# Will this change to a Trainium2 kernel pass its check?

The kernel runs 3 model parts in a row (gpt2xl, stablelm, starcoder3) on the 8 cores of one Trainium2 chip. It is written with Tile and Bass and kept as a source tree under src/, which a build step joins into one file. The check builds it, runs it in the instruction-level simulator with the race detector on, and compares the outputs with a reference. The source before the change passes.

## The change

~~~diff
--- a/src/common/arena.py
+++ b/src/common/arena.py
@@ -1,19 +1,13 @@
 from src.common.core import BF16
 LIMIT = 207 * 1024
 ALIGN = 32
-ORDERS = (
-    lambda size, born, dies: -size,
-    lambda size, born, dies: -size * (dies - born + 1),
-    lambda size, born, dies: (born - dies, -size),
-    lambda size, born, dies: (born, -size),
-)
 def size_of(dtype):
     return 2 if dtype == BF16 else 4
-def place(wanted, order):
+def place(wanted, free, order):
     offset, placed = {}, []
     for name, (size, born, dies) in sorted(wanted.items(), key=lambda kv: (order(*kv[1]), kv[0])):
         at = 0
-        for lo, hi in sorted((o, o + s) for o, s, b, d in placed if not (d < born or b > dies)):
+        for lo, hi in sorted((o, o + s) for o, s, b, d in placed if not (free(d, born) or free(dies, b))):
             if at + size <= lo:
                 break
             at = max(at, hi)
@@ -23,17 +17,31 @@
 class Arena:
     def __init__(self, pool, steps, buffers):
         self.pool, self.buffers = pool, buffers
-        when = {s: i for i, s in enumerate(steps)}
-        self.wanted = wanted = {n: (-(-size // ALIGN) * ALIGN, when[born], when[dies]) for n, (size, born, dies) in buffers.items()}
-        self.offset, self.top = min((place(wanted, order) for order in ORDERS), key=lambda plan: plan[1])
+        past = {}
+        def look(step):
+            if step not in past:
+                past[step] = set(steps[step]).union(*(look(p) for p in steps[step]))
+            return past[step]
+        for step in steps:
+            look(step)
+        self.free = free = lambda dies, born: dies in past[born]
+        count = {s: len(p) for s, p in past.items()}
+        self.wanted = wanted = {n: (-(-size // ALIGN) * ALIGN, born, dies) for n, (size, born, dies) in buffers.items()}
+        orders = (
+            lambda size, born, dies: -size,
+            lambda size, born, dies: -size * (count[dies] - count[born] + 3),
+            lambda size, born, dies: (count[born] - count[dies], -size),
+            lambda size, born, dies: (count[born], -size),
+        )
+        self.offset, self.top = min((place(wanted, free, order) for order in orders), key=lambda plan: plan[1])
         assert self.top <= LIMIT, f"SBUF: {self.top} bytes wanted, {LIMIT} there"
     def before(self, step):
-        born = [(self.offset[n], self.wanted[n]) for n, b in self.buffers.items() if b[1] == step]
+        born = [(self.offset[n], self.wanted[n][0]) for n, b in self.buffers.items() if b[1] == step]
         needs = set()
         for n, (size, _, dies) in self.wanted.items():
             at = self.offset[n]
-            if any(dies < b and at < o + s and o < at + size for o, (s, b, _) in born):
-                needs.add(self.buffers[n][2])
+            if self.free(dies, step) and any(at < o + s and o < at + size for o, s in born):
+                needs.add(dies)
         return needs
     def tile(self, name, shape, dtype):
         size = size_of(dtype)
--- a/src/common/exchange.py
+++ b/src/common/exchange.py
@@ -1,7 +1,7 @@
 from src.common.core import CORES, P
 from src.common.weave import Gap
 GROUP = [list(range(CORES))]
-LATENCY, BYTES_PER_NS = 2500, 170
+LATENCY, BYTES_PER_NS = 3000, 150
 class Link:
     def __init__(self, core, outs, sems):
         self.core, self.used = core, 0
--- a/src/common/softmax.py
+++ b/src/common/softmax.py
@@ -3,10 +3,10 @@
     nc = core.nc
     nc.vector.tensor_reduce(negmax, scores, AXIS.X, ALU.max, negate=True)
     nc.scalar.activation(p, scores, ACT.Exp, bias=negmax, scale=1.0, accum_out=total)
-def turn_weights(core, group, p, rows, blocks, width, out):
+def turn_weights(core, group, p, rows, blocks, width, out, on_act=False):
     nc = core.nc
     t = core.ps(group, [P, 8, P], BF16)
     for j in range(blocks):
         nc.tensor.transpose(t[0:width, j, 0:rows], p[:, j * width : (j + 1) * width], core.consts.ident[0:rows, 0:rows])
-    nc.vector.tensor_copy(out=out[0:width, 0:blocks, 0:rows], in_=t[0:width, 0:blocks, 0:rows])
+    (nc.scalar.copy if on_act else nc.vector.tensor_copy)(out[0:width, 0:blocks, 0:rows], t[0:width, 0:blocks, 0:rows])
 
--- a/src/gpt2xl/attention.py
+++ b/src/gpt2xl/attention.py
@@ -30,7 +30,7 @@
         h, sm = self.h, self.sm
         weights(self.core, scores(self.core, self.i, h), P, self.n, self.p[:, 0 : self.n], sm[:, h : h + 1], sm[:, 4 + h : 5 + h])
     def turn(self):
-        turn_weights(self.core, "turn", self.p, P, self.i + 1, P, self.pt)
+        turn_weights(self.core, "turn", self.p, P, self.i + 1, P, self.pt, on_act=self.h == 1)
     def mix(self, out):
         at, v = slice(self.h * DH, (self.h + 1) * DH), self.core.sb("v")
         for j in range(self.i + 1):
@@ -73,5 +73,6 @@
         yield Work(u.pe_ns())
         yield Gap(u.wait_ns())
     mixT = core.sb(f"mixT_{c.name}")
+    yield Gap(1500)
     yield core.link.scatter(core.sb(f"got_{c.name}")[:], mixT[:].rearrange("p s j t -> p s (j t)"))
 
--- a/src/gpt2xl/loads.py
+++ b/src/gpt2xl/loads.py
@@ -12,11 +12,11 @@
     tok = np.concatenate([np.stack([c.first + r * c.own + np.arange(c.own) for r in range(8)]) for c in (B, A)], axis=1)
     table = core.nc.inline_tensor(tok.astype(np.float32), name="token_numbers")
     ktok, qtok = core.sb("ktok", [96, 768], F32), core.sb("qtok", [96, 1], F32)
-    core.nc.scalar.dma_start(out=qtok[:], in_=table[core.own(1), :].rearrange("o t -> t o"))
-    core.nc.scalar.dma_start(out=ktok[:], in_=table[:, :].flatten().unsqueeze(0).to_broadcast([96, 768]))
+    core.nc.sync.dma_start(out=qtok[:], in_=table[core.own(1), :].rearrange("o t -> t o"))
+    core.nc.sync.dma_start(out=ktok[:], in_=table[:, :].flatten().unsqueeze(0).to_broadcast([96, 768]))
 def parity(core):
     table = core.nc.inline_tensor(np.array([[float((r + h) % 2 == 0) for h in range(2) for _ in range(DH)] for r in range(8)], np.float32), name="parity")
-    core.nc.scalar.dma_start(out=core.sb("parity", [P, 1], F32)[:], in_=table[core.own(1), :].rearrange("o t -> t o"))
+    core.nc.sync.dma_start(out=core.sb("parity", [P, 1], F32)[:], in_=table[core.own(1), :].rearrange("o t -> t o"))
 def own_rows(core):
     nc, x = core.nc, core.sb("x_own", [96, DP])
     src = core.ins[LAYER + "x"]
@@ -30,7 +30,7 @@
     return {k[len(LAYER):]: a for k, a in core.ins.items() if k.startswith(LAYER)}
 def first_vectors(core):
     v = given(core)
-    core.vec["g1"] = Vectors(core, "g1", [(n, KT, split(v[n], P)) for n in ("g_a", "b_a")], core.nc.scalar)
+    core.vec["g1"] = Vectors(core, "g1", [(n, KT, split(v[n], P)) for n in ("g_a", "b_a")], core.nc.sync)
 def head_vectors(core):
     v = given(core)
     q, k, val = (v[f"b_{n}"][core.own(HW)] for n in "qkv")
@@ -39,7 +39,7 @@
         ("qk0", 1, [(0, 0, q[0:P])]), ("qk1", 1, [(0, 0, q[P:HW]), (0, DH, k[P:HW])]), ("qk2", 1, [(0, 0, k[0:P])]),
         ("qk24", 1, [(0, 0, shared["q"]), (0, DH, shared["k"])]),
         ("v", 2, split(val, P) + [(1, DH, val[P:HW])]), ("v24", 1, [(0, 0, shared["v"])]), ("b_o", KT, split(v["b_o"], P)),
-    ], core.nc.scalar)
+    ], core.nc.sync)
 def mlp_vectors(core):
     v = given(core)
     core.vec["g2"] = Vectors(core, "g2", [(n, FT if n == "b_up" else KT, split(v[n], P)) for n in ("g_m", "b_m", "b_up", "b_down")], core.nc.sync)
@@ -54,8 +54,10 @@
     tiles_in(load, wqk[:, :, HW : HW + DH], k[:, P:HW])
     tiles_in(load, wqk[:, :, HW + DH : 2 * HW], k[:, 0:P])
     tiles_in(load, wv[:], w["v"][:, core.own(HW)])
+def head24(core):
+    load, w24 = lambda out, in_: core.nc.sync.dma_start(out=out, in_=in_), core.sb("w24")
     for i, n in enumerate("qkv"):
-        tiles_in(load, w24[:, :, i * DH : (i + 1) * DH], w[n][:, HEADS * 8 * DH : D])
+        tiles_in(load, w24[:, :, i * DH : (i + 1) * DH], core.ins[f"{LAYER}w_{n}"][:, HEADS * 8 * DH : D])
 def outputs(core):
     nc, load = core.nc, lambda out, in_: core.nc.sync.dma_start(out=out, in_=in_)
     wo, src = core.sb("wo", [P, KT, DP]), core.ins[LAYER + "w_o"]
--- a/src/gpt2xl/mlp.py
+++ b/src/gpt2xl/mlp.py
@@ -1,6 +1,7 @@
 from src.common.core import ACT, ALU, F32, P
 from src.common.gemm import gemm
 from src.common.norm import norm
+from src.common.weave import Gap
 from src.gpt2xl.config import EPS, FT, KT, LAST, frows
 from src.gpt2xl.qkv import tokens_of
 def norm2(core, c):
@@ -30,5 +31,6 @@
         else:
             core.nc.vector.tensor_copy(out=to[:, :, m, :], in_=src)
     yield from gemm(core, c.banks, KT, FT, c.n, lambda m, k: w[0 : frows(k), k, m * P : (m + 1) * P], lambda k: hid[0 : frows(k), k, :], evacuate)
+    yield Gap(700)
     yield core.link.scatter(core.sb(f"slots_{c.name}")[:], y[:])
 
--- a/src/gpt2xl/norm1.py
+++ b/src/gpt2xl/norm1.py
@@ -19,6 +19,7 @@
     for i in range(2):
         normalise(core, x[:, i, :], xn[:, i, :], core.sb(f"ln1_st{i}", [P, D // STATS + 1, 6], F32), P)
     g.turn()
+    yield Gap(9000)
     for first in range(0, KT, 4):
         ps = core.ps("turn", [P, 4, A.n], x.dtype)
         for k in range(first, min(KT, first + 4)):
@@ -29,6 +30,8 @@
             else:
                 nc.vector.tensor_scalar(h[:, k, :], ps[:, k - first, :], g.col("g_a", k), g.col("b_a", k), ALU.mult, ALU.add)
         yield Work(8 * product(P))
+        yield Gap(800)
+    core.vec["gh"].turn()
 def own_rows(core):
     nc, g, x, xn, tmp = core.nc, core.vec["g1"], core.sb("x_own"), core.sb("xn", [OWN, DP]), core.sb("ln1_tmp", [P, 8, OWN], F32)
     nc.gpsimd.memset(xn[:, D:DP], 0.0)
@@ -38,12 +41,12 @@
         nc.vector.tensor_tensor(tmp[:, 0:n, :], ps, g.wide("g_a", n, first, OWN), ALU.mult)
         for c in (B, A):
             nc.vector.tensor_tensor(own[c][:, first : first + n, :], tmp[:, 0:n, c.at : c.at + c.own], g.wide("b_a", n, first, c.own), ALU.add)
-    yield Gap(4000)
+    yield Gap(4500)
     turn_blocks(core, "turn", KT, lambda k: xn[:, k * P : (k + 1) * P], OWN, P, evacuate)
     yield Work(KT * product(OWN))
+    yield Gap(2500)
     core.link.gather(core.sb("h1_b")[:], own[B][:].rearrange("p k t -> p (k t)"))
 def residual(core):
-    core.vec["gh"].turn()
     nc, g, x, res = core.nc, core.vec["gh"], core.sb("x_own"), core.sb("xres", [P, KT, OWN], F32)
     def evacuate(first, n, ps):
         nc.vector.tensor_tensor(res[:, first : first + n, :], ps, g.wide("b_o", n, first, OWN), ALU.add)
--- a/src/gpt2xl/plan.py
+++ b/src/gpt2xl/plan.py
@@ -1,6 +1,6 @@
 from src.gpt2xl.config import A, B, DP, F, FT, HW, KT, T
 BUFFERS = {
-    "g1_rows": (256, "start", "ln1"), "g1": (4 * 26, "ln1", "own"), "gh_rows": (256, "start", "own"), "gh": (4 * 20, "own", "attn_b"),
+    "g1_rows": (256, "start", "ln1"), "g1": (4 * 26, "ln1", "own"), "gh_rows": (256, "start", "ln1"), "gh": (4 * 20, "ln1", "attn_b"),
     "g2_rows": (256, "start", "o_a"), "g2": (4 * 46, "o_a", "y0_b"), "qscale": (4, "start", "qkv_b"), "parity": (4, "start", "attn_b"),
     "wqk": (KT * 2 * HW * 2, "start", "qkv_b"), "wv": (KT * HW * 2, "start", "qkv_b"), "w24": (KT * HW * 2, "start", "h24"),
     "wo": (KT * DP * 2, "start", "o_b"), "wup": (KT * F * 2, "start", "up_b"), "wdn": (FT * DP * 2, "start", "down_b"),
@@ -15,7 +15,7 @@
     "h1_b": (KT * B.n * 2, "start", "qkv_b"), "k24": (T * 2, "start", "mix24"), "v24": (8 * 64 * 2, "start", "mix24"),
     "got_a": (8 * 2 * A.own * 2, "start", "o_a"), "got_b": (8 * 2 * B.own * 2, "start", "o_b"),
     "h2_a": (KT * A.n * 2, "start", "up_a"), "slots_a": (KT * A.n * 2, "start", "y0_a"),
-    "h2_b": (KT * B.n * 2, "link2", "up_b"), "slots_b": (KT * B.n * 2, "link2", "y0_b"),
+    "h2_b": (KT * B.n * 2, "link2", "up_b"), "slots_b": (KT * B.n * 2, "link3", "y0_b"),
 }
 for i in range(3):
     BUFFERS |= {f"ln1_st{i}": (5 * 6 * 4, "start", "own")}
--- a/src/schedule.py
+++ b/src/schedule.py
@@ -25,19 +25,24 @@
     "gemm": (0, 1), "gemm_b": (2, 3), "score": (4, 5), "turn": (6,), "mix": (7,), "long": (4, 5, 6),
 }
 EPSILONS = (1e-05, 1e-06)
-STEPS = (
-    "start", "ln1", "own", "qkv_a", "h24", "attn_a", "qkv_b", "mix24", "ld_sgu", "o_a", "up_a", "down_a", "attn_b", "link2", "y0_a", "s_in", "o_b", "rows_a",
-    "ld_sdn", "s_up", "ld_cqkv", "s_down", "up_b", "ld_ckv", "s_out", "c_in", "rows_s", "ld_co", "c_keys", "c_qkv", "down_b", "c_attn", "y0_b", "rows_b", "end",
-)
+STEPS = {
+    "start": (), "ln1": ("start",), "own": ("ln1",), "qkv_a": ("ln1",), "h24": ("own",), "attn_a": ("qkv_a",), "qkv_b": ("h24",), "mix24": ("qkv_b",),
+    "attn_b": ("qkv_b", "attn_a"), "ld_sgu": ("mix24", "attn_a"), "o_a": ("attn_a", "mix24"), "up_a": ("o_a",), "down_a": ("up_a",),
+    "link2": ("down_a", "attn_b"), "y0_a": ("link2",), "rows_a": ("y0_a",), "o_b": ("link2",), "up_b": ("o_b", "s_up"), "down_b": ("up_b", "link3"),
+    "y0_b": ("down_b",), "rows_b": ("y0_b",), "s_in": ("y0_a",), "s_up": ("s_in", "ld_sgu"), "ld_sdn": ("o_b",), "s_down": ("s_up", "ld_sdn"),
+    "link3": ("s_down", "o_b", "rows_a"), "s_out": ("link3",), "rows_s": ("s_out",), "ld_cqkv": ("s_up", "o_b"), "ld_ckv": ("s_down",), "ld_co": ("s_down",),
+    "c_in": ("s_out",), "c_keys": ("ld_ckv",), "c_qkv": ("c_in", "ld_cqkv"), "c_attn": ("c_qkv", "c_keys"), "end": ("c_attn", "ld_co"),
+}
 def start(core):
     core.consts = Consts(core, EPSILONS)
+    core.nc.scalar.preload_act_table_set(ROOT_SET)
     loads.own_rows(core)
     loads.first_vectors(core)
-    core.nc.scalar.preload_act_table_set(ROOT_SET)
+    loads.heads(core)
     loads.head_vectors(core)
+    loads.head24(core)
     loads.own_tokens(core)
     loads.parity(core)
-    loads.heads(core)
     loads.outputs(core)
     loads.mlp_vectors(core)
     loads.mlp(core)
@@ -50,12 +55,16 @@
     ], 7)
 def second_link(core):
     core.link.close()
-    dram = {"y0_a": (A.n, D), "y0_b": (B.n, D), "y1": (256, 2048), "y2": (24, 3072)}
-    core.dram = {n: core.nc.dram_tensor(n + "_all", list(s), BF16) for n, s in dram.items()}
+    core.dram = {n: core.nc.dram_tensor(n + "_all", list(s), BF16) for n, s in {"y0_a": (A.n, D), "y0_b": (B.n, D), "y1": (256, 2048), "y2": (24, 3072)}.items()}
     core.link = Link(core, [
-        core.sb("h2_b", [P, 8, KT * B.own])[:], core.sb("slots_b", [P, 8, KT * B.own])[:], core.sb("s_h", [P, 8, 512])[:], core.sb("s_slots", [P, 8, 512])[:],
-        core.sb("c_got", [P, 8, 96])[:], core.sb("c_slots", [P, 8, 84])[:], core.sb("c_mixall", [P, 8, 72])[:], *(t[:, :] for t in core.dram.values()),
-    ], 11)
+        core.sb("h2_b", [P, 8, KT * B.own])[:], core.sb("s_h", [P, 8, 512])[:], core.sb("s_slots", [P, 8, 512])[:], core.dram["y0_a"][:, :],
+    ], 4)
+def third_link(core):
+    core.link.close()
+    core.link = Link(core, [
+        core.sb("slots_b", [P, 8, KT * B.own])[:], core.sb("c_got", [P, 8, 96])[:], core.sb("c_slots", [P, 8, 84])[:], core.sb("c_mixall", [P, 8, 72])[:],
+        *(core.dram[n][:, :] for n in ("y0_b", "y1", "y2")),
+    ], 7)
 def wait(step):
     yield Wait(step)
 def main_line(core):
@@ -80,6 +89,9 @@
     yield from step("s_up", s_mlp.gate_up)
     yield Wait("ld_sdn")
     yield from step("s_down", s_mlp.down)
+    yield Wait("o_b")
+    yield Wait("rows_a")
+    yield from step("link3", third_link)
     yield from step("s_out", s_output.finish)
     w.spawn("rows_s", step("rows_s", s_output.rows_out))
     yield from step("c_in", c_qkv.rope, c_norm.norm_in)
@@ -103,6 +115,7 @@
     yield Wait("link2")
     yield from step("o_b", b(oproj.project), b(mlp.norm2))
     yield from step("up_b", b(mlp.up))
+    yield Wait("link3")
     yield from step("down_b", b(mlp.down))
     yield from step("y0_b", b(output.finish))
     yield from step("rows_b", b(output.rows_out))
--- a/src/stablelm/mlp.py
+++ b/src/stablelm/mlp.py
@@ -1,5 +1,6 @@
 from src.common.core import ACT, ALU, F32, P
 from src.common.gemm import gemm
+from src.common.weave import Gap
 from src.stablelm.config import FT, KT, OWN, OWNERS, TOKENS, frows
 def gate_up(core):
     nc, wg, wu = core.nc, core.sb("s_wg"), core.sb("s_wu")
@@ -28,5 +29,6 @@
         src = ps.rearrange("p (s t) -> p s t", t=OWN)
         (nc.scalar.copy if m % 2 else nc.vector.tensor_copy)(to[:, 0:OWNERS, m, :], src)
     yield from gemm(core, "gemm", KT, FT, TOKENS, lambda m, k: w[0 : frows(k), k, m * P : (m + 1) * P], lambda k: hid[0 : frows(k), k, :], evacuate)
+    yield Gap(700)
     yield core.link.scatter(core.sb("s_slots")[:], y[:])
 
--- a/src/starcoder3/plan.py
+++ b/src/starcoder3/plan.py
@@ -6,10 +6,10 @@
     "c_wqkv": (ROWS * TILES * 128 * 2, "ld_cqkv", "c_qkv"), "c_wo": (KT * 384 * 2, "ld_co", "end"),
     "c_k": (PAIRS * BLOCKS * 128 * 2, "ld_ckv", "c_keys"), "c_v": (PAIRS * BLOCKS * 128 * 2, "ld_ckv", "end"), "c_kT": (PAIRS * KT_COLS * 2, "c_keys", "end"),
     "c_x": (WIDE * 4, "c_in", "c_in"), "c_c": (WIDE * 4, "c_in", "c_in"), "c_sq": (WIDE * 4, "c_in", "c_in"), "c_st": (3 * OWN * 4, "c_in", "c_in"),
-    "c_hx": (2 * WIDE * 2, "c_in", "c_qkv"), "c_got": (2 * WIDE * 2, "link2", "end"), "c_slots": (8 * TILES * SEQS * 2, "link2", "c_attn"),
+    "c_hx": (2 * WIDE * 2, "c_in", "c_qkv"), "c_got": (2 * WIDE * 2, "link3", "end"), "c_slots": (8 * TILES * SEQS * 2, "link3", "c_attn"),
     "c_part": (8 * TILES * SEQS * 2, "c_qkv", "c_attn"), "c_qkv32": (TILES * SEQS * 4, "c_attn", "c_attn"),
     "c_q": (PAIRS * 32 * 2, "c_keys", "c_attn"), "c_vT": (PAIRS * 2, "c_attn", "c_attn"), "c_vn": (PAIRS * 128 * 2, "c_attn", "end"),
-    "c_mix": (72 * 2, "c_attn", "end"), "c_mixall": (8 * 72 * 2, "link2", "end"),
+    "c_mix": (72 * 2, "c_attn", "end"), "c_mixall": (8 * 72 * 2, "link3", "end"),
     "c_y": (ROWS * 24 * 4, "end", "end"), "c_yT": (ROWS * 24 * 2, "end", "end"), "c_rows": (384 * 2, "end", "end"),
 }
 for i in range(2):
~~~

## Review

The diff replaces the linear STEPS list in src/schedule.py with a dependency graph and splits the second link in two. The question for this look, taken from those hunks: which Wait, spawn and step calls really order the steps?

~~~text
$ cat -n src/schedule.py | sed -n '1,80p'
1	from src.common.arena import Arena
2	from src.common.banks import Banks
3	from src.common.consts import BUFFERS as CONST_BUFFERS
4	from src.common.consts import Consts
5	from src.common.core import BF16, P, Core
6	from src.common.exchange import Link
7	from src.common.norm import ROOT_SET
8	from src.common.weave import Gap, Wait, Weave
9	from src.gpt2xl import attention, head24, loads, mlp, norm1, oproj, output, qkv
10	from src.gpt2xl.config import A, B, D, DH, KT, OWN
11	from src.gpt2xl.plan import BUFFERS as GPT2XL_BUFFERS
12	from src.stablelm import loads as s_loads
13	from src.stablelm import mlp as s_mlp
14	from src.stablelm import norm as s_norm
15	from src.stablelm import output as s_output
16	from src.stablelm.plan import BUFFERS as STABLELM_BUFFERS
17	from src.starcoder3 import attention as c_attention
18	from src.starcoder3 import keys as c_keys
19	from src.starcoder3 import loads as c_loads
20	from src.starcoder3 import norm as c_norm
21	from src.starcoder3 import output as c_output
22	from src.starcoder3 import qkv as c_qkv
23	from src.starcoder3.plan import BUFFERS as STARCODER3_BUFFERS
24	BANKS = {
25	    "gemm": (0, 1), "gemm_b": (2, 3), "score": (4, 5), "turn": (6,), "mix": (7,), "long": (4, 5, 6),
26	}
27	EPSILONS = (1e-05, 1e-06)
28	STEPS = (
29	    "start", "ln1", "own", "qkv_a", "h24", "attn_a", "qkv_b", "mix24", "ld_sgu", "o_a", "up_a", "down_a", "attn_b", "link2", "y0_a", "s_in", "o_b", "rows_a",
30	    "ld_sdn", "s_up", "ld_cqkv", "s_down", "up_b", "ld_ckv", "s_out", "c_in", "rows_s", "ld_co", "c_keys", "c_qkv", "down_b", "c_attn", "y0_b", "rows_b", "end",
31	)
32	def start(core):
33	    core.consts = Consts(core, EPSILONS)
34	    loads.own_rows(core)
35	    loads.first_vectors(core)
36	    core.nc.scalar.preload_act_table_set(ROOT_SET)
37	    loads.head_vectors(core)
38	    loads.own_tokens(core)
39	    loads.parity(core)
40	    loads.heads(core)
41	    loads.outputs(core)
42	    loads.mlp_vectors(core)
43	    loads.mlp(core)
44	    s_loads.vectors(core)
45	    c_loads.vectors(core)
46	    core.link = Link(core, [
47	        core.sb("h1_b", [P, 8, KT * B.own])[:], core.sb("k24", [DH, 8, OWN])[:], core.sb("v24", [OWN, 8, DH])[:],
48	        core.sb("got_a", [P, 8, 2 * A.own])[:], core.sb("got_b", [P, 8, 2 * B.own])[:],
49	        core.sb("h2_a", [P, 8, KT * A.own])[:], core.sb("slots_a", [P, 8, KT * A.own])[:],
50	    ], 7)
51	def second_link(core):
52	    core.link.close()
53	    dram = {"y0_a": (A.n, D), "y0_b": (B.n, D), "y1": (256, 2048), "y2": (24, 3072)}
54	    core.dram = {n: core.nc.dram_tensor(n + "_all", list(s), BF16) for n, s in dram.items()}
55	    core.link = Link(core, [
56	        core.sb("h2_b", [P, 8, KT * B.own])[:], core.sb("slots_b", [P, 8, KT * B.own])[:], core.sb("s_h", [P, 8, 512])[:], core.sb("s_slots", [P, 8, 512])[:],
57	        core.sb("c_got", [P, 8, 96])[:], core.sb("c_slots", [P, 8, 84])[:], core.sb("c_mixall", [P, 8, 72])[:], *(t[:, :] for t in core.dram.values()),
58	    ], 11)
59	def wait(step):
60	    yield Wait(step)
61	def main_line(core):
62	    w = core.weave
63	    step = lambda name, *stages: w.step(name, *((lambda s=s: s(core)) for s in stages))
64	    a = lambda stage: lambda core: stage(core, A)
65	    yield from step("ln1", norm1.chunk_a)
66	    w.spawn("b", chunk_b(core))
67	    yield from step("qkv_a", a(qkv.queries_keys), a(qkv.values))
68	    yield from step("attn_a", a(attention.attention))
69	    yield Wait("mix24")
70	    core.vec["g2"].turn()
71	    yield from step("o_a", a(oproj.project), a(mlp.norm2))
72	    yield from step("up_a", a(mlp.up))
73	    yield from step("down_a", a(mlp.down))
74	    yield Wait("attn_b")
75	    yield from step("link2", second_link)
76	    yield from step("y0_a", a(output.finish))
77	    w.spawn("rows_a", step("rows_a", a(output.rows_out)))
78	    yield from step("s_in", s_norm.norm_in)
79	    yield Wait("ld_sgu")
80	    yield from step("s_up", s_mlp.gate_up)
~~~

Lines 61-80 show the main line from ln1 to s_up; chunk b is spawned after ln1 and the old STEPS order was one linear list. This look asks what the remainder of src/schedule.py shows: the rest of the main line, chunk b's order, the loader lines that carry ld_sgu, ld_sdn, ld_cqkv, ld_ckv and ld_co, and the end step.

~~~text
$ cat -n src/schedule.py | sed -n '80,150p'
80	    yield from step("s_up", s_mlp.gate_up)
81	    yield Wait("ld_sdn")
82	    yield from step("s_down", s_mlp.down)
83	    yield from step("s_out", s_output.finish)
84	    w.spawn("rows_s", step("rows_s", s_output.rows_out))
85	    yield from step("c_in", c_qkv.rope, c_norm.norm_in)
86	    yield Wait("ld_cqkv")
87	    yield from step("c_qkv", c_qkv.project)
88	    yield Wait("c_keys")
89	    yield from step("c_attn", c_qkv.turn, c_attention.attend)
90	    yield Wait("ld_co")
91	    yield from step("end", c_output.project)
92	def chunk_b(core):
93	    w = core.weave
94	    step = lambda name, *stages: w.step(name, *((lambda s=s: s(core)) for s in stages))
95	    b = lambda stage: lambda core: stage(core, B)
96	    yield from step("own", norm1.own_rows, norm1.residual)
97	    yield from step("h24", head24.project, head24.mask)
98	    yield Gap(6000)
99	    yield from step("qkv_b", b(qkv.queries_keys), b(qkv.values))
100	    w.spawn("attn_b", step("attn_b", lambda core: wait("attn_a"), b(attention.attention)), first=True)
101	    yield from step("mix24", head24.attend)
102	    yield Wait("attn_b")
103	    yield Wait("link2")
104	    yield from step("o_b", b(oproj.project), b(mlp.norm2))
105	    yield from step("up_b", b(mlp.up))
106	    yield from step("down_b", b(mlp.down))
107	    yield from step("y0_b", b(output.finish))
108	    yield from step("rows_b", b(output.rows_out))
109	def late_loads(core):
110	    step = lambda name, *stages: core.weave.step(name, *((lambda s=s: s(core)) for s in stages))
111	    yield from step("ld_sgu", s_loads.gate_up)
112	    yield from step("ld_sdn", s_loads.down)
113	    yield from step("ld_cqkv", c_loads.projections)
114	    yield from step("ld_ckv", c_loads.cache)
115	    core.weave.spawn("keys", step("c_keys", c_keys.turn_keys))
116	    yield from step("ld_co", c_loads.output)
117	def run(tc, ins, outs):
118	    core = Core(tc, ins, outs)
119	    with tc.sbuf_pool(name="arena", bufs=1) as sb, tc.psum_pool(name="banks", bufs=1) as ps, tc.manual_schedule():
120	        core.arena = Arena(sb, STEPS, {**CONST_BUFFERS, **GPT2XL_BUFFERS, **STABLELM_BUFFERS, **STARCODER3_BUFFERS})
121	        core.banks = Banks(ps, BANKS)
122	        core.weave = w = Weave(core.arena)
123	        start(core)
124	        w.done.add("start")
125	        w.spawn("loads", late_loads(core))
126	        w.spawn("main", main_line(core))
127	        w.run()
128	        core.link.close()
~~~

Lines 80-128 show chunk b from own to rows_b, the late loads in five steps, and an Arena handed to Weave. The new graph gives up_b an edge from s_up, though chunk_b holds no Wait("s_up"). The question, from the Weave import at line 8: does Weave take waits from the arena's graph, and how do spawn, step, Wait and Gap order instructions?

~~~text
$ cat -n src/common/weave.py | sed -n '1,80p'
1	NS_PER_COLUMN = 1 / 1.95
2	LEAST_NS = 38
3	class Work(float):
4	    pass
5	class Gap(float):
6	    pass
7	class Wait(str):
8	    pass
9	def product(columns):
10	    return max(LEAST_NS, columns * NS_PER_COLUMN)
11	class Thread:
12	    def __init__(self, name, stages, ready):
13	        self.name, self.stages, self.ready, self.needs = name, stages, ready, None
14	class Weave:
15	    def __init__(self, arena):
16	        self.arena = arena
17	        self.threads, self.done, self.clock, self.log = [], set(), 0.0, []
18	    def spawn(self, name, stages, first=False):
19	        self.threads.insert(0 if first else len(self.threads), Thread(name, stages, self.clock))
20	    def step(self, name, *stages):
21	        for need in sorted(self.arena.before(name)):
22	            yield Wait(need)
23	        began = self.clock
24	        for stage in stages:
25	            items = stage()
26	            if items is not None:
27	                yield from items
28	        self.done.add(name)
29	        self.log.append((name, began, self.clock))
30	    def _next(self):
31	        for thread in self.threads:
32	            if thread.needs is not None and thread.needs in self.done:
33	                thread.needs, thread.ready = None, max(thread.ready, self.clock)
34	        able = [t for t in self.threads if t.needs is None]
35	        assert able, f"all threads wait: {[(t.name, t.needs) for t in self.threads]}"
36	        now = [t for t in able if t.ready <= self.clock]
37	        if not now:
38	            self.clock = min(t.ready for t in able)
39	            now = [t for t in able if t.ready <= self.clock]
40	        return now[0]
41	    def run(self):
42	        while self.threads:
43	            thread = self._next()
44	            item = next(thread.stages, None)
45	            if item is None:
46	                self.threads.remove(thread)
47	            elif isinstance(item, Work):
48	                self.clock += item
49	            elif isinstance(item, Gap):
50	                thread.ready = self.clock + item
51	            else:
52	                thread.needs = str(item)
~~~

weave.py lines 20-22 show that step takes waits from arena.before, so the graph only permits sharing and a real overlap yields a Wait on the dying step. The question for src/common/arena.py, also in the diff: how are tiles placed there?

~~~text
$ cat -n src/common/arena.py | sed -n '1,60p'
1	from src.common.core import BF16
2	LIMIT = 207 * 1024
3	ALIGN = 32
4	ORDERS = (
5	    lambda size, born, dies: -size,
6	    lambda size, born, dies: -size * (dies - born + 1),
7	    lambda size, born, dies: (born - dies, -size),
8	    lambda size, born, dies: (born, -size),
9	)
10	def size_of(dtype):
11	    return 2 if dtype == BF16 else 4
12	def place(wanted, order):
13	    offset, placed = {}, []
14	    for name, (size, born, dies) in sorted(wanted.items(), key=lambda kv: (order(*kv[1]), kv[0])):
15	        at = 0
16	        for lo, hi in sorted((o, o + s) for o, s, b, d in placed if not (d < born or b > dies)):
17	            if at + size <= lo:
18	                break
19	            at = max(at, hi)
20	        offset[name] = at
21	        placed.append((at, size, born, dies))
22	    return offset, max(o + s for o, s, _, _ in placed)
23	class Arena:
24	    def __init__(self, pool, steps, buffers):
25	        self.pool, self.buffers = pool, buffers
26	        when = {s: i for i, s in enumerate(steps)}
27	        self.wanted = wanted = {n: (-(-size // ALIGN) * ALIGN, when[born], when[dies]) for n, (size, born, dies) in buffers.items()}
28	        self.offset, self.top = min((place(wanted, order) for order in ORDERS), key=lambda plan: plan[1])
29	        assert self.top <= LIMIT, f"SBUF: {self.top} bytes wanted, {LIMIT} there"
30	    def before(self, step):
31	        born = [(self.offset[n], self.wanted[n]) for n, b in self.buffers.items() if b[1] == step]
32	        needs = set()
33	        for n, (size, _, dies) in self.wanted.items():
34	            at = self.offset[n]
35	            if any(dies < b and at < o + s and o < at + size for o, (s, b, _) in born):
36	                needs.add(self.buffers[n][2])
37	        return needs
38	    def tile(self, name, shape, dtype):
39	        size = size_of(dtype)
40	        for n in shape[1:]:
41	            size *= n
42	        assert size <= self.buffers[name][0], f"{name} needs {size} bytes, the plan has {self.buffers[name][0]}"
43	        return self.pool.tile(list(shape), dtype, name=name, offset=self.offset[name])
~~~

The question for the plan, which the diff changes at gh_rows, gh and slots_b: what are the birth and death steps of each tile there?

~~~text
$ cat -n src/gpt2xl/plan.py | sed -n '1,45p'
1	from src.gpt2xl.config import A, B, DP, F, FT, HW, KT, T
2	BUFFERS = {
3	    "g1_rows": (256, "start", "ln1"), "g1": (4 * 26, "ln1", "own"), "gh_rows": (256, "start", "own"), "gh": (4 * 20, "own", "attn_b"),
4	    "g2_rows": (256, "start", "o_a"), "g2": (4 * 46, "o_a", "y0_b"), "qscale": (4, "start", "qkv_b"), "parity": (4, "start", "attn_b"),
5	    "wqk": (KT * 2 * HW * 2, "start", "qkv_b"), "wv": (KT * HW * 2, "start", "qkv_b"), "w24": (KT * HW * 2, "start", "h24"),
6	    "wo": (KT * DP * 2, "start", "o_b"), "wup": (KT * F * 2, "start", "up_b"), "wdn": (FT * DP * 2, "start", "down_b"),
7	    "x_a": (2 * DP * 2, "start", "ln1"), "xn_a": (2 * DP * 2, "start", "ln1"), "x_own": (DP * 2, "start", "own"), "xn": (DP * 2, "start", "own"),
8	    "ln1_tmp": (8 * 96 * 4, "start", "own"), "xres": (KT * 96 * 4, "own", "o_b"),
9	    "h1_a": (KT * A.n * 2, "ln1", "qkv_a"), "h1c_b": (KT * B.n * 2, "qkv_b", "qkv_b"),
10	    "qk0": (T * 2, "qkv_a", "attn_b"), "qk1": (T * 2, "qkv_a", "attn_b"), "qk2": (T * 2, "qkv_a", "attn_b"), "k2lo": (T * 2, "qkv_a", "attn_b"),
11	    "v": (6 * HW * 2, "qkv_a", "attn_b"),
12	    "qk24": (96 * 2, "h24", "mix24"), "v24o": (64 * 2, "h24", "mix24"),
13	    "mask24": (T * 2, "h24", "mix24"), "ktok": (T * 4, "start", "mix24"), "qtok": (4, "start", "mix24"),
14	    "mix24": (128 * 2, "mix24", "mix24"), "p24": (T * 2, "mix24", "mix24"), "pt24": (8 * 128 * 2, "mix24", "mix24"), "sm24": (32, "mix24", "mix24"), "mix24T": (96 * 2, "mix24", "o_b"),
15	    "h1_b": (KT * B.n * 2, "start", "qkv_b"), "k24": (T * 2, "start", "mix24"), "v24": (8 * 64 * 2, "start", "mix24"),
16	    "got_a": (8 * 2 * A.own * 2, "start", "o_a"), "got_b": (8 * 2 * B.own * 2, "start", "o_b"),
17	    "h2_a": (KT * A.n * 2, "start", "up_a"), "slots_a": (KT * A.n * 2, "start", "y0_a"),
18	    "h2_b": (KT * B.n * 2, "link2", "up_b"), "slots_b": (KT * B.n * 2, "link2", "y0_b"),
19	}
20	for i in range(3):
21	    BUFFERS |= {f"ln1_st{i}": (5 * 6 * 4, "start", "own")}
22	for i in range(2):
23	    BUFFERS |= {f"p{i}": (T * 2, "h24", "attn_b"), f"pt{i}": (8 * 128 * 2, "h24", "attn_b"), f"sm{i}": (32, "h24", "attn_b"), f"mix{i}": (2 * 128 * 2, "h24", "attn_b")}
24	for c in (A, B):
25	    n = c.name
26	    own = KT * c.own * 2
27	    BUFFERS |= {
28	        f"h1own_{n}": (own, "start", "h24"), f"mixT_{n}": (2 * c.n * 2, f"attn_{n}", f"o_{n}"),
29	        f"x2_{n}": (2 * own, f"o_{n}", f"y0_{n}"), f"c_{n}": (2 * own, f"o_{n}", f"o_{n}"), f"thirds_{n}": (4 * c.own * 2, f"o_{n}", f"o_{n}"), f"sq_{n}": (2 * own, f"o_{n}", f"o_{n}"),
30	        f"st_{n}": (3 * c.own * 4, f"o_{n}", f"o_{n}"), f"h2own_{n}": (own, f"o_{n}", f"up_{n}"),
31	        f"hid_{n}": (FT * c.n * 2, f"up_{n}", f"down_{n}"), f"y_{n}": (8 * own, f"down_{n}", "link2" if n == "a" else "y0_b"),
32	        f"y0T_{n}": (own, f"y0_{n}", f"rows_{n}"), f"y0_{n}": (DP * 2, f"rows_{n}", f"rows_{n}"),
33	    }
~~~

arena.py line 43 gives fixed offsets, and plan.py lines 4-33 show births and deaths; p0, pt0, sm0, mix0 are born at h24, while x_own and xn die at own. The hazards are the first use of p0 by attn_a without h24, slots_b and c tiles born at link3, gh turned at ln1, and the semaphores of three links. The question for src/gpt2xl/attention.py, from its hunk: which of those tiles does attn_a use, and does it wait for h24?

~~~text
$ cat -n src/gpt2xl/attention.py | sed -n '1,77p'
1	from src.common.core import ALU, AXIS, ACT, BF16, F32, P
2	from src.common.softmax import turn_weights, weights
3	from src.common.weave import Gap, Work, product
4	from src.gpt2xl.config import DH, HEADS, HW
5	BANK_KEYS = 512
6	def head(core, h):
7	    qk = [core.sb(f"qk{m}") for m in range(3)]
8	    if h == 2:
9	        return qk[1][0:DH, :], core.sb("k2lo")[:]
10	    at = slice(h * DH, (h + 1) * DH)
11	    return qk[0][at, :], qk[2][at, :]
12	def scores(core, i, h):
13	    nc, n = core.nc, (i + 1) * P
14	    q, k = head(core, h)
15	    span = -(-n // BANK_KEYS)
16	    s = core.ps("score", [P, BANK_KEYS * span], F32, span)
17	    for first in range(0, n, BANK_KEYS):
18	        last = min(n, first + BANK_KEYS)
19	        diagonal = last == n
20	        nc.tensor.matmul(s[:, first:last], lhsT=q[:, i * P : n], rhs=k[:, first:last], start=True, stop=not diagonal)
21	        if diagonal:
22	            nc.tensor.matmul(s[:, n - P : n], lhsT=core.consts.ident[:], rhs=core.consts.causal[:], start=False, stop=True)
23	    return s[:, 0:n]
24	class Unit:
25	    def __init__(self, core, c, i, h, turn):
26	        self.core, self.c, self.i, self.h, self.n = core, c, i, h, (i + 1) * P
27	        self.p, self.pt = core.sb(f"p{turn % 2}", [P, 768]), core.sb(f"pt{turn % 2}", [P, 8, P])
28	        self.sm = core.sb(f"sm{i % 2}", [P, 8], F32)
29	    def score(self):
30	        h, sm = self.h, self.sm
31	        weights(self.core, scores(self.core, self.i, h), P, self.n, self.p[:, 0 : self.n], sm[:, h : h + 1], sm[:, 4 + h : 5 + h])
32	    def turn(self):
33	        turn_weights(self.core, "turn", self.p, P, self.i + 1, P, self.pt)
34	    def mix(self, out):
35	        at, v = slice(self.h * DH, (self.h + 1) * DH), self.core.sb("v")
36	        for j in range(self.i + 1):
37	            self.core.nc.tensor.matmul(out[:, at], lhsT=self.pt[:, j, :], rhs=v[:, j, at], start=j == 0, stop=j == self.i)
38	    def pe_ns(self):
39	        return product(self.n) + product(P) + (self.i + 1) * (product(P) + product(DH))
40	    def wait_ns(self):
41	        return max(0.0, 2.1 * self.n + 500 - self.pe_ns())
42	def close_tile(core, c, i, mix):
43	    nc, g, sm, per = core.nc, core.vec["gh"], core.sb(f"sm{i % 2}"), P // c.own
44	    out, mixT = core.sb(f"mix{i % 2}", [P, 2 * P]), core.sb(f"mixT_{c.name}", [P, 8, 2, c.own])
45	    nc.vector.reciprocal(sm[:, 4 : 4 + HEADS], sm[:, 4 : 4 + HEADS])
46	    nc.vector.tensor_tensor(out[:, 0:HW].rearrange("p (h e) -> p h e", e=DH), mix[:].rearrange("p (h e) -> p h e", e=DH),
47	                            sm[:, 4 : 4 + HEADS].unsqueeze(2).to_broadcast([P, HEADS, DH]), ALU.mult)
48	    nc.gpsimd.tensor_copy(out=out[:, HW : 2 * P], in_=out[:, P:HW])
49	    t = core.ps("turn", [P, 2, P], BF16)
50	    for j in range(2):
51	        nc.tensor.transpose(t[:, j, :], out[:, j * P : (j + 1) * P], core.consts.ident[:])
52	    s = (i - c.tiles[0]) * per
53	    for j in range(2):
54	        src = t[:, j, :].rearrange("p (s t) -> p s t", t=c.own)
55	        half = core.sb("parity")[:, 0:1] if j else 1.0
56	        nc.vector.tensor_scalar(mixT[:, s : s + per, j, :], src, g.col("v", j), half, ALU.add, ALU.mult)
57	def attention(core, c):
58	    units = [Unit(core, c, i, h, i * HEADS + h) for i in c.tiles for h in range(HEADS)]
59	    mixes = {}
60	    for step in range(len(units) + 2):
61	        if step < len(units):
62	            units[step].score()
63	        if 1 <= step <= len(units):
64	            units[step - 1].turn()
65	        if step >= 2:
66	            u = units[step - 2]
67	            if u.h == 0:
68	                mixes[u.i] = core.ps("mix", [P, HW], F32)
69	            u.mix(mixes[u.i])
70	            if u.h == HEADS - 1:
71	                close_tile(core, c, u.i, mixes[u.i])
72	        u = units[min(step, len(units) - 1)]
73	        yield Work(u.pe_ns())
74	        yield Gap(u.wait_ns())
75	    mixT = core.sb(f"mixT_{c.name}")
76	    yield core.link.scatter(core.sb(f"got_{c.name}")[:], mixT[:].rearrange("p s j t -> p s (j t)"))
~~~

attention.py lines 27-31 show attn_a uses p0, pt0, sm0 from its first unit, and lines 57-76 hold no wait for h24; the tiles may thus be touched before own is done. Whether they share bytes with x_own or xn depends on the placement. The question, from the buffer dicts at schedule.py line 120: which other tiles compete for offsets, with what size, birth and death?

~~~text
$ grep -rnE '"[sc]_[a-z0-9A-Z_{}]*": \(|^BUFFERS|^    "[a-z0-9_]+": \(.*"end"|BUFFERS \|?=|for . in range\(.*\):$' src
src/starcoder3/output.py:10:    for m in range(ROWS):
src/starcoder3/output.py:11:        for h in range(HEADS):
src/starcoder3/plan.py:4:BUFFERS = {
src/starcoder3/plan.py:5:    "c_vec_rows": (256, "start", "c_in"), "c_vec": (4 * 81, "c_in", "end"), "c_rope": (128 * 4, "c_in", "end"), "c_sin": (4, "c_in", "c_in"),
src/starcoder3/plan.py:6:    "c_wqkv": (ROWS * TILES * 128 * 2, "ld_cqkv", "c_qkv"), "c_wo": (KT * 384 * 2, "ld_co", "end"),
src/starcoder3/plan.py:7:    "c_k": (PAIRS * BLOCKS * 128 * 2, "ld_ckv", "c_keys"), "c_v": (PAIRS * BLOCKS * 128 * 2, "ld_ckv", "end"), "c_kT": (PAIRS * KT_COLS * 2, "c_keys", "end"),
src/starcoder3/plan.py:8:    "c_x": (WIDE * 4, "c_in", "c_in"), "c_c": (WIDE * 4, "c_in", "c_in"), "c_sq": (WIDE * 4, "c_in", "c_in"), "c_st": (3 * OWN * 4, "c_in", "c_in"),
src/starcoder3/plan.py:9:    "c_hx": (2 * WIDE * 2, "c_in", "c_qkv"), "c_got": (2 * WIDE * 2, "link2", "end"), "c_slots": (8 * TILES * SEQS * 2, "link2", "c_attn"),
src/starcoder3/plan.py:10:    "c_part": (8 * TILES * SEQS * 2, "c_qkv", "c_attn"), "c_qkv32": (TILES * SEQS * 4, "c_attn", "c_attn"),
src/starcoder3/plan.py:11:    "c_q": (PAIRS * 32 * 2, "c_keys", "c_attn"), "c_vT": (PAIRS * 2, "c_attn", "c_attn"), "c_vn": (PAIRS * 128 * 2, "c_attn", "end"),
src/starcoder3/plan.py:12:    "c_mix": (72 * 2, "c_attn", "end"), "c_mixall": (8 * 72 * 2, "link2", "end"),
src/starcoder3/plan.py:13:    "c_y": (ROWS * 24 * 4, "end", "end"), "c_yT": (ROWS * 24 * 2, "end", "end"), "c_rows": (384 * 2, "end", "end"),
src/starcoder3/plan.py:15:for i in range(2):
src/starcoder3/plan.py:16:    BUFFERS |= {f"c_p{i}": (KT_COLS * 2, "c_attn", "end"), f"c_pT{i}": (12 * 128 * 2, "c_attn", "end"), f"c_sm{i}": (32, "c_attn", "end")}
src/starcoder3/attention.py:31:            for j in range(first, last):
src/starcoder3/attention.py:43:            for b in range(BLOCKS):
src/starcoder3/attention.py:59:    for b in range(SEQS):
src/starcoder3/loads.py:16:        for i in range(ROWS):
src/starcoder3/loads.py:21:        for b in range(PAIRS // KV):
src/starcoder3/loads.py:26:    for k in range(0, KT, 6):
src/starcoder3/qkv.py:13:        for j in range(HALF):
src/starcoder3/qkv.py:14:            for i in range(ROWS):
src/starcoder3/qkv.py:41:    for b in range(SEQS):
src/starcoder3/qkv.py:48:    for i in range(PAIRS):
src/starcoder3/keys.py:10:    for i in range(PAIRS):
src/common/turn.py:7:        for j in range(n):
src/common/turn.py:14:        for j in range(n):
src/common/gemm.py:6:    for m in range(m_tiles):
src/common/gemm.py:9:        for k in range(k_tiles):
src/common/consts.py:3:BUFFERS = {"ident": (P * 2, "start", "end"), "causal": (P * 2, "start", "end"), "ones": (P * 4, "start", "end"), "eps": (32, "start", "end")}
src/common/exchange.py:26:    for b in range(banks):
src/common/exchange.py:28:        for r in range(parts):
src/common/softmax.py:9:    for j in range(blocks):
src/gpt2xl/norm1.py:9:    for i in range(n):
src/gpt2xl/norm1.py:19:    for i in range(2):
src/gpt2xl/norm1.py:24:        for k in range(first, min(KT, first + 4)):
src/gpt2xl/norm1.py:25:            for i in range(2):
src/gpt2xl/head24.py:15:        for k in range(KT):
src/gpt2xl/head24.py:19:        for k in range(KT):
src/gpt2xl/head24.py:45:    for r in range(8):
(66 lines in all)
~~~

The plan lines of gpt2xl seen before hold names such as KT, DP and A.own without their values. The question for this look: which numbers do the constants of the config files stand for?

~~~text
$ grep -rnE '^[A-Z][A-Z0-9_, ]* = ' src
src/main.py:2:ALL = ("core_a", "core_b", "hbm")
src/starcoder3/config.py:1:D, KT = 3072, 24
src/starcoder3/config.py:2:TOKENS, SEQS = 24, 3
src/starcoder3/config.py:3:HEADS, KV, GROUP, DH = 24, 2, 12, 128
src/starcoder3/config.py:4:PAIRS = SEQS * KV
src/starcoder3/config.py:5:CACHE, BLOCKS = 1408, 11
src/starcoder3/config.py:6:KEYS = CACHE + 1
src/starcoder3/config.py:7:OWN = 16
src/starcoder3/config.py:8:ROWS = KT // 8
src/starcoder3/config.py:9:TILES = HEADS + 2 * KV
src/starcoder3/config.py:10:EPS = 1e-05
src/starcoder3/config.py:11:SCALE = 0.088388348
src/starcoder3/plan.py:2:WIDE = KT * OWN
src/starcoder3/plan.py:3:KT_COLS = CACHE + 8
src/starcoder3/plan.py:4:BUFFERS = {
src/starcoder3/attention.py:6:SLOT = 32
src/starcoder3/attention.py:7:BANK_KEYS = 512
src/starcoder3/loads.py:4:LAYER = "starcoder3_"
src/starcoder3/qkv.py:6:HALF = TILES // 2
src/schedule.py:24:BANKS = {
src/schedule.py:27:EPSILONS = (1e-05, 1e-06)
src/schedule.py:28:STEPS = (
src/common/turn.py:2:SLOTS = 8
src/common/norm.py:3:ROOT_SET = "natural_log_exp_and_others"
src/common/arena.py:2:LIMIT = 207 * 1024
src/common/arena.py:3:ALIGN = 32
src/common/arena.py:4:ORDERS = (
src/common/core.py:3:BF16 = mybir.dt.bfloat16
src/common/core.py:4:F32 = mybir.dt.float32
src/common/core.py:5:ALU = mybir.AluOpType
src/common/core.py:6:ACT = mybir.ActivationFunctionType
src/common/core.py:7:AXIS = mybir.AxisListType
src/common/core.py:8:CORES = 8
src/common/core.py:9:P = 128
src/common/gemm.py:3:BURST = 1000
src/common/banks.py:1:BANK = 2048
src/common/weave.py:1:NS_PER_COLUMN = 1 / 1.95
src/common/weave.py:2:LEAST_NS = 38
src/common/consts.py:2:MASKED = -1e30
src/common/consts.py:3:BUFFERS = {"ident": (P * 2, "start", "end"), "causal": (P * 2, "start", "end"), "ones": (P * 4, "start", "end"), "eps": (32, "start", "end")}
(68 lines in all)
~~~

The two greps gave the starcoder3 sizes and the const tiles, but the lines shown leave out the stablelm plan and the values of KT, DP, F and T for gpt2xl. The starcoder3 loads of cache and output weights are large and late. The question, following the STABLELM_BUFFERS import at schedule.py line 16: what sizes and lifetimes does src/stablelm/plan.py add to the placement?

~~~text
$ cat -n src/stablelm/plan.py | sed -n '1,40p'
1	from src.stablelm.config import F, FT, KT, OWN, TOKENS
2	WIDE = KT * OWN
3	BUFFERS = {
4	    "s_vec_rows": (256, "start", "s_in"), "s_vec": (4 * 32, "s_in", "s_in"),
5	    "s_wg": (KT * F * 2, "ld_sgu", "s_up"), "s_wu": (KT * F * 2, "ld_sgu", "s_up"), "s_wd": (FT * KT * 128 * 2, "ld_sdn", "s_down"),
6	    "s_x": (WIDE * 4, "s_in", "s_out"), "s_c": (WIDE * 4, "s_in", "s_in"), "s_sq": (WIDE * 4, "s_in", "s_in"), "s_st": (3 * OWN * 4, "s_in", "s_in"),
7	    "s_own": (WIDE * 2, "s_in", "s_up"), "s_h": (8 * WIDE * 2, "link2", "s_up"), "s_slots": (8 * WIDE * 2, "link2", "s_out"),
8	    "s_t0": (TOKENS * 4, "s_up", "s_up"), "s_t1": (TOKENS * 4, "s_up", "s_up"), "s_hid": (FT * TOKENS * 2, "s_up", "s_down"),
9	    "s_y": (8 * WIDE * 2, "s_down", "s_out"), 
10	    "s_y1T": (WIDE * 2, "s_out", "rows_s"), "s_rows": (2 * KT * 128, "rows_s", "rows_s"),
11	}
~~~

The plan of stablelm is read; its config constants and those of gpt2xl are missing. The question: which numeric constants and chunk definitions does the gpt2xl folder hold for the size of x_own, and which yields order ln1 and own there?

~~~text
$ grep -rnE '^[A-Z][A-Z0-9_, ]* = |Chunk|yield|core\.sb\("(x_own|xn|ln1_tmp)"|"gh"|gemm\(' src/gpt2xl
src/gpt2xl/norm1.py:6:STATS = 400
src/gpt2xl/norm1.py:31:        yield Work(8 * product(P))
src/gpt2xl/norm1.py:33:    nc, g, x, xn, tmp = core.nc, core.vec["g1"], core.sb("x_own"), core.sb("xn", [OWN, DP]), core.sb("ln1_tmp", [P, 8, OWN], F32)
src/gpt2xl/norm1.py:41:    yield Gap(4000)
src/gpt2xl/norm1.py:43:    yield Work(KT * product(OWN))
src/gpt2xl/norm1.py:46:    core.vec["gh"].turn()
src/gpt2xl/norm1.py:47:    nc, g, x, res = core.nc, core.vec["gh"], core.sb("x_own"), core.sb("xres", [P, KT, OWN], F32)
src/gpt2xl/norm1.py:51:    yield Work(KT * product(OWN))
src/gpt2xl/config.py:1:T, D, KT, LAST = 768, 1600, 13, 64
src/gpt2xl/config.py:2:DP = KT * 128
src/gpt2xl/config.py:3:HEADS, DH = 3, 64
src/gpt2xl/config.py:4:HW = HEADS * DH
src/gpt2xl/config.py:5:F, FT, FLAST = 800, 7, 32
src/gpt2xl/config.py:6:EPS = 1e-05
src/gpt2xl/config.py:7:SCALE = 0.125
src/gpt2xl/config.py:8:OWN = 96
src/gpt2xl/config.py:9:class Chunk:
src/gpt2xl/config.py:15:A, B = Chunk("a", 0, 256), Chunk("b", 256, 512)
src/gpt2xl/output.py:13:    yield Work(8 * product(KT * c.own))
src/gpt2xl/output.py:14:    yield Gap(KT * c.own * 1.05 + 300)
src/gpt2xl/output.py:21:    yield Work(KT * product(P))
src/gpt2xl/output.py:22:    yield core.link.gather(out[:, :], rows[:, 0:D], "R t d -> S (R t) d")
src/gpt2xl/mlp.py:11:    yield from norm(core, "turn", x2[:], *work, st, KT, LAST, c.own, EPS, g.wide("g_m", KT, 0, c.own), g.wide("b_m", KT, 0, c.own), own[:])
src/gpt2xl/mlp.py:14:    yield gap
src/gpt2xl/mlp.py:21:    yield from gemm(core, c.banks, FT, KT, c.n, lambda m, k: w[:, k, m * P : m * P + frows(m)], lambda k: h[:, :, k, :], evacuate, frows)
src/gpt2xl/mlp.py:32:    yield from gemm(core, c.banks, KT, FT, c.n, lambda m, k: w[0 : frows(k), k, m * P : (m + 1) * P], lambda k: hid[0 : frows(k), k, :], evacuate)
src/gpt2xl/mlp.py:33:    yield core.link.scatter(core.sb(f"slots_{c.name}")[:], y[:])
src/gpt2xl/head24.py:9:    nc, g, w = core.nc, core.vec["gh"], core.sb("w24")
src/gpt2xl/head24.py:22:    yield Work(4 * KT * product(64))
src/gpt2xl/head24.py:29:    nc, g = core.nc, core.vec["gh"]
src/gpt2xl/head24.py:39:    yield Work(4 * product(T // 2))
src/gpt2xl/head24.py:40:    yield Gap(2200)
src/gpt2xl/head24.py:42:    yield Work(8 * product(OWN))
src/gpt2xl/head24.py:43:    yield Gap(1000)
src/gpt2xl/head24.py:50:    yield Work(8 * product(DH))
src/gpt2xl/head24.py:51:    yield Gap(600)
src/gpt2xl/plan.py:2:BUFFERS = {
src/gpt2xl/plan.py:3:    "g1_rows": (256, "start", "ln1"), "g1": (4 * 26, "ln1", "own"), "gh_rows": (256, "start", "own"), "gh": (4 * 20, "own", "attn_b"),
src/gpt2xl/attention.py:5:BANK_KEYS = 512
src/gpt2xl/attention.py:43:    nc, g, sm, per = core.nc, core.vec["gh"], core.sb(f"sm{i % 2}"), P // c.own
(51 lines in all)
~~~

The greps gave KT 13, DP 1664 and T 768, the plan listing the stablelm sizes by name; in size order pt0 is placed later than x_own, and it may take bytes of tiles that die in a predecessor of h24. Weave line 40 takes the first able thread that is ready, main before b. The question for src/gpt2xl/qkv.py, from the qkv calls at schedule.py line 67: does qkv_a yield a Gap or wait that lets own finish before attn_a?

~~~text
$ cat -n src/gpt2xl/qkv.py | sed -n '1,65p'
1	from src.common.core import ALU, F32, P
2	from src.common.gemm import gemm
3	from src.common.weave import Gap, Work, product
4	from src.gpt2xl.config import B, DH, HW, KT, SCALE, T
5	def tokens_of(core, name, c):
6	    return core.sb(f"{name}_{c.name}")[:].rearrange("p r (k t) -> p r k t", t=c.own)
7	def input_of(core, c, k):
8	    return tokens_of(core, "h1", c)[:, :, k, :] if c is B else core.sb("h1_a")[:, k, :]
9	def scales(core):
10	    if "qscale" not in core.kept:
11	        s = core.sb("qscale", [P, 1], F32)
12	        core.nc.gpsimd.memset(s[:], SCALE)
13	        core.nc.gpsimd.memset(s[DH:P, :], 1.0)
14	    return core.sb("qscale")
15	def queries_keys(core, c):
16	    nc, g, w = core.nc, core.vec["gh"], core.sb("wqk")
17	    mixed = scales(core)
18	    dst = [core.sb(f"qk{m}", [P, T]) for m in range(3)]
19	    at = slice(c.first, c.first + c.n)
20	    def evacuate(m, ps):
21	        scale = (SCALE, mixed[:, 0:1], 1.0)[m]
22	        nc.vector.tensor_scalar(dst[m][:, at], ps, g.col(f"qk{m}"), scale, ALU.add, ALU.mult)
23	    yield from gemm(core, c.banks, 3, KT, c.n, lambda m, k: w[:, k, m * P : (m + 1) * P], lambda k: input_of(core, c, k), evacuate)
24	    k2, ps = core.sb("k2lo", [DH, T]), core.ps(c.banks, [P, c.n], F32)
25	    nc.tensor.matmul(ps[0:DH, :], lhsT=core.consts.ident[DH:P, DH:P], rhs=dst[1][DH:P, at], start=True, stop=True)
26	    nc.scalar.copy(k2[:, at], ps[0:DH, :])
27	def values(core, c):
28	    nc, w, v = core.nc, core.sb("wv"), core.sb("v", [P, 6, HW])
29	    h = core.sb("h1_a")
30	    if c is B:
31	        h = core.sb("h1c_b", [P, KT, c.n])
32	        nc.vector.tensor_copy(out=h[:].rearrange("p k (r t) -> p r k t", t=c.own), in_=tokens_of(core, "h1", c))
33	    for i in c.tiles:
34	        at = i * P - c.first
35	        acc = core.ps(c.banks, [P, HW], F32)
36	        for k in range(KT):
37	            nc.tensor.matmul(acc[:], lhsT=h[:, k, at : at + P], rhs=w[:, k, :], start=k == 0, stop=k == KT - 1)
38	        nc.scalar.copy(v[:, i, :], acc[:])
39	        yield Work(KT * product(HW))
~~~

The question for src/common/core.py, from the core.sb calls at attention.py lines 27-28: when is a tile made and released?

~~~text
$ cat -n src/common/core.py | sed -n '1,70p'
1	import concourse.bass as bass
2	from concourse import mybir
3	BF16 = mybir.dt.bfloat16
4	F32 = mybir.dt.float32
5	ALU = mybir.AluOpType
6	ACT = mybir.ActivationFunctionType
7	AXIS = mybir.AxisListType
8	CORES = 8
9	P = 128
10	class Core:
11	    def __init__(self, tc, ins, outs):
12	        self.tc, self.nc, self.ins, self.outs = tc, tc.nc, ins, outs
13	        self.pid = tc.nc.partition_id()
14	        self.arena = self.banks = self.consts = self.link = self.weave = None
15	        self.kept, self.vec, self.dram = {}, {}, {}
16	    def sb(self, name, shape=None, dtype=BF16):
17	        if name not in self.kept:
18	            assert shape is not None, f"{name} is used before it is made"
19	            self.kept[name] = self.arena.tile(name, shape, dtype)
20	        return self.kept[name]
21	    def ps(self, group, shape, dtype=F32, span=1):
22	        return self.banks.tile(group, shape, dtype, span)
23	    def own(self, n, base=0):
24	        return bass.ds(self.pid * n + base, n)
~~~

qkv.py lines 15-39 show Work but no Gap and no wait for own (gemm.py was not read); core.py lines 16-20 make a tile at its first core.sb with no release there. How Tile treats an overlap was not read, so a slot cycle is likely rather than shown. The question for the check: do attn_a's tiles and x_own or xn block each other?

## Verdict

1. The change replaces the linear STEPS by a graph and moves gh.turn from residual into chunk_a. Weave lines 20-22 add waits for real overlaps with the steps in past.
2. plan.py line 23 still gives p0, pt0, sm0 and mix0 birth at h24; line 7 gives x_own and xn death at own. own is in past[h24], so they may share bytes.
3. attention.py lines 27-28 (p0, pt0, sm0) and 44 (mix0) make these tiles in attn_a, whose past is qkv_a, ln1, start. before("attn_a") cannot name own. Before, qkv_a read gh, which residual turned, so own likely came first through an overlap wait.
4. schedule.py lines 65-68 run main without waiting for b. weave.py line 40 prefers main, and own_rows yields Gap(4500) before its transposes, so attn_a likely starts before own has issued its last reads.
5. In size order the first fit likely puts pt0 on x_own; which order wins was not worked out in full, so the overlap stays likely.
6. The new tile likely waits for the release of x_own or xn, whose last reads come later on the engines, behind instructions that need the new tile. That is likely a cycle.
7. Still open: semaphore reuse over three links, queue moves to sync, slots_b and c tiles at link3, and the bank order. They weigh less.

Forecast: deadlock.

## The check

~~~text
tile_stack_gpt2xl_stablelm_starcoder3.py: 37 modules, 1258 lines
E   concourse.bass_interp.DeadlockException: Deadlock detected!
E   Tile p0_393 (needed by I-403, InstActivation from src/common/softmax.py:5) is waiting for a slot of tag 'offset=165568 bytes=1536 bufs=1 align_bytes=32' of pool 'arena' (bufs=1); live tiles on the bytes of that tag's free slots: x_own_125.
E   If tiles on the same bytes must be live at the same time, give one of them other bytes, for example with offset= or a larger ring window.
Core 0 deadlocked waiting for tile slot p0_393 (space=SB, bytes=196608, tag=Some("offset=165568 bytes=1536 bufs=1 align_bytes=32_arena_102")) in I-403
(cores stuck: [0]; every core's waits and its program are in check.log)
1 failed
~~~

## Finding the cause

The check names p0 waiting for its slot at offset 165568 while x_own is live, which answers the question: attn_a's tile and x_own block each other. This look asks which lines make or use the tiles p, pt, sm and mix with an index, so that their birth can be moved to the step that first uses them.

~~~text
$ grep -rnE 'f"(p|pt|sm|mix)\{|"(p|pt|sm|mix)[01]"' src
src/gpt2xl/plan.py:23:    BUFFERS |= {f"p{i}": (T * 2, "h24", "attn_b"), f"pt{i}": (8 * 128 * 2, "h24", "attn_b"), f"sm{i}": (32, "h24", "attn_b"), f"mix{i}": (2 * 128 * 2, "h24", "attn_b")}
src/gpt2xl/attention.py:27:        self.p, self.pt = core.sb(f"p{turn % 2}", [P, 768]), core.sb(f"pt{turn % 2}", [P, 8, P])
src/gpt2xl/attention.py:28:        self.sm = core.sb(f"sm{i % 2}", [P, 8], F32)
src/gpt2xl/attention.py:43:    nc, g, sm, per = core.nc, core.vec["gh"], core.sb(f"sm{i % 2}"), P // c.own
src/gpt2xl/attention.py:44:    out, mixT = core.sb(f"mix{i % 2}", [P, 2 * P]), core.sb(f"mixT_{c.name}", [P, 8, 2, c.own])
~~~

The death steps in the plan are also worth checking against each user in the new graph. The question for this look: in which files of gpt2xl do lines fetch a tile by name, and does some step besides own use x_own?

~~~text
$ grep -rnE 'core\.sb\("(x_own|xn|xres|ln1_tmp|h1_a|ktok|qtok|k24|v24|mix24T|parity|qscale)"|vec\["g[12h]"\]' src/gpt2xl
src/gpt2xl/norm1.py:16:    nc, g, x, xn = core.nc, core.vec["g1"], core.sb("x_a"), core.sb("xn_a", [P, 2, DP])
src/gpt2xl/norm1.py:17:    h = core.sb("h1_a", [P, KT, A.n])
src/gpt2xl/norm1.py:34:    core.vec["gh"].turn()
src/gpt2xl/norm1.py:36:    nc, g, x, xn, tmp = core.nc, core.vec["g1"], core.sb("x_own"), core.sb("xn", [OWN, DP]), core.sb("ln1_tmp", [P, 8, OWN], F32)
src/gpt2xl/norm1.py:50:    nc, g, x, res = core.nc, core.vec["gh"], core.sb("x_own"), core.sb("xres", [P, KT, OWN], F32)
src/gpt2xl/mlp.py:8:    nc, g, n = core.nc, core.vec["g2"], c.name
src/gpt2xl/mlp.py:17:    nc, g, h, w = core.nc, core.vec["g2"], tokens_of(core, "h2", c), core.sb("wup")
src/gpt2xl/head24.py:9:    nc, g, w = core.nc, core.vec["gh"], core.sb("w24")
src/gpt2xl/head24.py:23:    core.link.gather(core.sb("k24")[:], qk[DH:P, :])
src/gpt2xl/head24.py:24:    core.link.gather(core.sb("v24")[:], v[:])
src/gpt2xl/head24.py:27:    nc.vector.tensor_scalar(m[:], core.sb("ktok")[:], core.sb("qtok")[:, 0:1], MASKED, ALU.is_gt, ALU.mult)
src/gpt2xl/head24.py:29:    nc, g = core.nc, core.vec["gh"]
src/gpt2xl/head24.py:30:    q, k, v, m = core.sb("qk24"), core.sb("k24"), core.sb("v24"), core.sb("mask24")
src/gpt2xl/head24.py:47:    out, outT = core.sb("mix24", [OWN, DH]), core.sb("mix24T", [DH, OWN])
src/gpt2xl/attention.py:43:    nc, g, sm, per = core.nc, core.vec["gh"], core.sb(f"sm{i % 2}"), P // c.own
src/gpt2xl/attention.py:55:        half = core.sb("parity")[:, 0:1] if j else 1.0
src/gpt2xl/loads.py:14:    ktok, qtok = core.sb("ktok", [96, 768], F32), core.sb("qtok", [96, 1], F32)
src/gpt2xl/loads.py:19:    core.nc.sync.dma_start(out=core.sb("parity", [P, 1], F32)[:], in_=table[core.own(1), :].rearrange("o t -> t o"))
src/gpt2xl/loads.py:21:    nc, x = core.nc, core.sb("x_own", [96, DP])
src/gpt2xl/loads.py:33:    core.vec["g1"] = Vectors(core, "g1", [(n, KT, split(v[n], P)) for n in ("g_a", "b_a")], core.nc.sync)
src/gpt2xl/loads.py:38:    core.vec["gh"] = Vectors(core, "gh", [
src/gpt2xl/loads.py:45:    core.vec["g2"] = Vectors(core, "g2", [(n, FT if n == "b_up" else KT, split(v[n], P)) for n in ("g_m", "b_m", "b_up", "b_down")], core.nc.sync)
src/gpt2xl/qkv.py:8:    return tokens_of(core, "h1", c)[:, :, k, :] if c is B else core.sb("h1_a")[:, k, :]
src/gpt2xl/qkv.py:11:        s = core.sb("qscale", [P, 1], F32)
src/gpt2xl/qkv.py:14:    return core.sb("qscale")
src/gpt2xl/qkv.py:16:    nc, g, w = core.nc, core.vec["gh"], core.sb("wqk")
src/gpt2xl/qkv.py:29:    h = core.sb("h1_a")
src/gpt2xl/oproj.py:9:    return out + [(DH, 12, core.sb("mix24T")[:, c.at : c.at + c.own])]
src/gpt2xl/oproj.py:12:    x2, res, todo = core.sb(f"x2_{c.name}", [P, KT, n], F32), core.sb("xres"), passes(core, c)
~~~

The two greps showed attention.py lines 27, 28 and 44 as the makers of the indexed tiles p, pt, sm and mix, and norm1.py lines 36 and 50 as readers of x_own in own. The question for the run: is the wrong birth step the whole cause, or does another hazard follow?

The message names p0 at offset 165568, 1536 bytes, which waits for its slot while x_own is live. src/gpt2xl/plan.py line 23 gives p, pt, sm and mix the birth h24, but attention.py lines 27, 28 and 44 make them in attn_a. The change's STEPS graph gives attn_a the predecessors qkv_a, ln1 and start; own and h24 are not among them. Since own lies in past["h24"], place may put p0 on x_own, and before("attn_a") looks at tiles born at attn_a, so no Wait on own is put there. attn_a then makes p0 before residual, norm1.py line 50, has read x_own. The later reads of x_own likely stand behind instructions that need p0. The new graph has no path from own to attn_a, while the old list put own first; that likely set it off, though no run isolates it from the rest of the change.

~~~diff
--- a/src/gpt2xl/plan.py
+++ b/src/gpt2xl/plan.py
@@ -20,7 +20,7 @@
 for i in range(3):
     BUFFERS |= {f"ln1_st{i}": (5 * 6 * 4, "start", "own")}
 for i in range(2):
-    BUFFERS |= {f"p{i}": (T * 2, "h24", "attn_b"), f"pt{i}": (8 * 128 * 2, "h24", "attn_b"), f"sm{i}": (32, "h24", "attn_b"), f"mix{i}": (2 * 128 * 2, "h24", "attn_b")}
+    BUFFERS |= {f"p{i}": (T * 2, "attn_a", "attn_b"), f"pt{i}": (8 * 128 * 2, "attn_a", "attn_b"), f"sm{i}": (32, "attn_a", "attn_b"), f"mix{i}": (2 * 128 * 2, "attn_a", "attn_b")}
 for c in (A, B):
     n = c.name
     own = KT * c.own * 2
~~~

With birth at attn_a, the p, pt, sm and mix tiles may share bytes with tiles whose death lies in past["attn_a"], so x_own and xn keep their bytes. The arena likely stays below LIMIT and the check likely passes.

~~~text
tile_stack_gpt2xl_stablelm_starcoder3.py: 37 modules, 1258 lines
Relative error of output 0 in the simulator: 3.917e-03
Relative error of output 1 in the simulator: 5.489e-03
Relative error of output 2 in the simulator: 6.168e-03
1 passed
~~~

## Why

In src/gpt2xl/plan.py, line 23 gave p, pt, sm and mix the birth h24, while attention.py lines 27, 28 and 44 make them in attn_a. In the new STEPS graph own precedes h24, so p0 could be placed on x_own, which dies at own; but own does not precede attn_a, and before("attn_a") named no wait on it. The build stopped with a deadlock: p0 waited for its slot at offset 165568 while x_own was live. With only the birth moved to attn_a, the check passed. The runs do not isolate which later instructions closed the cycle, nor which part of the change exposed the birth. The pattern: birth h24 passed with the linear list and failed with the changed version, whose graph does not put h24 before attn_a; birth attn_a, where the tiles are made, held there.

Read before the verdict: src/schedule.py:1-80, src/schedule.py:80-150, src/common/weave.py:1-80, src/common/arena.py:1-60, src/gpt2xl/plan.py:1-45, src/gpt2xl/attention.py:1-77, src/stablelm/plan.py:1-40, src/gpt2xl/qkv.py:1-65, src/common/core.py:1-70.
